# Will this change to a Trainium2 kernel pass its check?

The kernel runs 3 model parts in a row (glmedge, zamba, falcon3) on the 8 cores of one Trainium2 chip. It is written with Tile and Bass and kept as a source tree under src/, which a build step joins into one file. The check builds it, runs it in the instruction-level simulator with the race detector on, and compares the outputs with a reference. The source before the change passes.

## The change

~~~diff
--- a/src/common/sems.py
+++ b/src/common/sems.py
@@ -1,7 +1,7 @@
 from types import SimpleNamespace
 from src.common import exchange, stream
 NAMES = """
-    const_dve const_pool early angles small steps vec_pe vec_dve x0 x1 x2
+    const_dve const_pool early angles small steps wk wv vec_pe vec_dve x0 x1 x2
     prep_pe prep_dve tab_dve tab_pe tab_act own_act own_pool stat_act norm_act norm_pe bc_act
     qkv_pe qkv_act qkv_dve perm_pe v_act
     att_pe att_max att_act att_dve att_tp att_pt att_pv att_mix
--- a/src/falcon3/plan.py
+++ b/src/falcon3/plan.py
@@ -12,5 +12,5 @@
     ("part", "weights", S5 + 3264, [128, 256], BF16), ("fsum", "keys", 4096, [128, 2, 512], F32), ("fy", "keys", 8192, [128, 16, 2, 16], BF16),
 ]
 K, V, Q, WK, WV, O = (8, 9), (3, 2), (10, 0), 11, 1, (8, 9)
-FULL_K, FULL_V, FULL_Q, FULL_WK, FULL_WV, FULL_O = (32, 64), (96, 96), (64, 96), 32, 96, (64, 96)
+FULL_K, FULL_V, FULL_Q, FULL_WK, FULL_WV, FULL_O = (32, 64), (96, 96), (64, 64), 32, 96, (64, 96)
 
--- a/src/glmedge/loads.py
+++ b/src/glmedge/loads.py
@@ -1,12 +1,16 @@
 from src.common import exchange, stream
-from src.glmedge import plan
+from src.glmedge import plan, prep
 def _w(k, name):
     return k.ins["glmedge_" + name]
 def first(k):
     to = stream.view(k, plan.WKV, 2, 16, 128)
-    kv = (plan.WKV, None, [(to[:, i], _w(k, n).rearrange("(p k) c -> p k c", k=16)) for i, n in enumerate(("w_k", "w_v"))])
+    kv = [(to[:, i], _w(k, n).rearrange("(p k) c -> p k c", k=16)) for i, n in enumerate(("w_k", "w_v"))]
+    k.sp.dma_start(out=kv[0][0], in_=kv[0][1]).then_inc(k.s.wk, 16)
     to, of = stream.view(k, plan.WQ, 16, 256), _w(k, "w_q").rearrange("(p k) c -> p k c", k=16)
-    return [kv, (plan.WQ, None, [(to[:, a:a + 8, :], of[:, a:a + 8, :]) for a in (0, 8)])]
+    stream.emit(k, [(plan.WQ, None, [(to[:, a:a + 8, :], of[:, a:a + 8, :]) for a in (0, 8)])])
+    prep.fetch(k, 1)
+    k.sp.dma_start(out=kv[1][0], in_=kv[1][1]).then_inc(k.s.wv, 16)
+    prep.fetch(k, 2)
 def _columns(k, first, half, free=(None, None)):
     to, out = stream.area(k, first, 3, 2, 16, 384), []
     for i, name in enumerate(("w_gate", "w_up")):
--- a/src/glmedge/plan.py
+++ b/src/glmedge/plan.py
@@ -13,5 +13,5 @@
     ("sq", "scratch", 11776, [128, 2, 2, 128], BF16),
 ]
 WKV, WQ, WO, WGU, WD = 0, 1, 2, (3, 6), (9, 10, 0)
-FULL_WD = (32, 32, 64)
+FULL_WD = (32, 32, 32)
 
--- a/src/glmedge/prep.py
+++ b/src/glmedge/prep.py
@@ -13,14 +13,14 @@
     k.dve.wait_ge(s.angles, 32)
     for to, of in ((t.cosd, t.cosn), (t.sind, t.sinn)):
         k.dve.tensor_copy(to[:, :, 0:64].rearrange("p b (i two) -> p b i two", two=2), of[:].unsqueeze(3).to_broadcast([128, 3, 32, 2])).then_inc(s.tab_dve, 1)
-def transpose(k, b):
+def transpose(k, b, span=range(4)):
     t, s = k.t, k.s
     chunks = t.x[:, b, :].rearrange("p (q k) -> p q k", k=16)
     if b == 0:
         k.pe.wait_ge(s.const_dve, consts.IDENT)
         k.dve.wait_ge(s.tab_dve, 1)
     k.pe.wait_ge((s.x0, s.x1, s.x2)[b], 16)
-    for g in range(4):
+    for g in span:
         n, half = 4 * b + g, k.bank[g % 2][:].bitcast(BF16)
         if n >= 2:
             k.pe.wait_ge(s.prep_dve, n - 1)
@@ -37,11 +37,12 @@
     k.act.wait_ge(k.s.stat_act, b + 1)
     k.act.wait_ge(k.s.const_dve, consts.IDENT)
     norm.root(k, slice(b, b + 1), 2048, k.t.eps6, 2 * b)
-def scale_tables(k):
+def scale_tables(k, b):
     k.dve.wait_ge(k.s.tab_act, 2)
-    k.dve.wait_ge(k.s.bc_act, 3)
+    k.dve.wait_ge(k.s.bc_act, b + 1)
     for table in (k.t.cosT, k.t.sinT):
-        k.dve.tensor_tensor(out=table[:], in0=table[:], in1=k.t.bc[:, 0:3, :].rearrange("p b t -> p (b t)"), op=OP.mult).then_inc(k.s.tab_dve, 1)
+        part = table[:, b * 128:(b + 1) * 128]
+        k.dve.tensor_tensor(out=part, in0=part, in1=k.t.bc[:, b, :], op=OP.mult).then_inc(k.s.tab_dve, 1)
 def warm(k, n):
     k.pe.wait_ge(k.s.const_dve, 1)
     for _ in range(n):
--- a/src/glmedge/qkv.py
+++ b/src/glmedge/qkv.py
@@ -7,7 +7,7 @@
     x, out = t.xg[:, :, b * 128:(b + 1) * 128], ps[:, i * 128:(i + 1) * 128]
     if i == 0:
         if b == 0:
-            k.pe.wait_ge(s.full[plan.WKV], 32)
+            k.pe.wait_ge(s.wk, 16)
         elif b == 2:
             k.pe.wait_ge(s.v_act, 1)
         k.pe.wait_ge(s.prep_dve, 4 * b + 4)
@@ -17,6 +17,8 @@
         w = kv[:, 0] if i == 0 else q[:, :, i * 128 - 128:i * 128]
         matmul.run(k, out, [(w[:, c, :], x[:, c, :]) for c in range(16)])
         return
+    if b == 0:
+        k.pe.wait_ge(s.wv, 16)
     matmul.run(k, out, [(x[:, c, :], kv[:, 1, c, :]) for c in range(16)]).then_inc(s.qkv_pe, 1)
     k.act.wait_ge(s.qkv_pe, b + 1)
     if b == 2:
@@ -32,7 +34,7 @@
     k.pe.wait_ge(s.qkv_dve, 3 * b)
     k.pe.matmul(ps[:, 0:384], t.perm[:], t.raw[:, b % 2].rearrange("p i t -> p (i t)"), start=True, stop=True).then_inc(s.perm_pe, 1)
     k.dve.wait_ge(s.qkv_act, b + 1)
-    k.dve.wait_ge(s.tab_dve, 5)
+    k.dve.wait_ge(s.tab_dve, 5 + 2 * b)
     k.dve.wait_ge(s.qkv_dve, 3 * b)
     k.dve.tensor_tensor(out=t.ra[:], in0=t.raw[:, b % 2], in1=table(t.cosT), op=OP.mult).then_inc(s.qkv_dve, 1)
     k.dve.wait_ge(s.perm_pe, b + 1)
--- a/src/schedule.py
+++ b/src/schedule.py
@@ -12,40 +12,47 @@
 FRONT, REAR = (0, 1), (2, 3)
 def start(k):
     vectors.gain(k)
-    for b in range(3):
-        prep.fetch(k, b)
+    prep.fetch(k, 0)
     vectors.angles(k)
-    stream.emit(k, loads.first(k))
+    loads.first(k)
     vectors.load(k)
     for layer_loads in (loads.early, vectors.steps, loads.late, zloads.early, floads.keys, zloads.last, floads.loads, floads.last):
         stream.emit(k, layer_loads(k))
     k.act.preload_act_table_set(norm.TABLE)
     consts.emit(k)
     prep.gain(k)
+def rotary(k, b):
+    norm.spread(k, b, 5, 2 * b + 2)
+    prep.scale_tables(k, b)
+    qkv.rotate(k, b)
 def glmedge(k):
     prep.warm(k, 24)
-    for b in range(3):
-        prep.transpose(k, b)
-        prep.statistics(k, b)
+    prep.transpose(k, 0)
+    prep.statistics(k, 0)
+    prep.warm(k, 16)
+    qkv.project(k, 0, 0)
     prep.double(k)
     prep.turn_tables(k)
-    norm.spread(k, 0, 5, 6, 3)
-    prep.scale_tables(k)
-    prep.warm(k, 40)
-    for i in range(4):
-        qkv.project(k, 0, i)
+    qkv.project(k, 0, 1)
+    qkv.project(k, 0, 2)
+    prep.transpose(k, 1)
+    qkv.project(k, 0, 3)
     qkv.values(k, 0)
+    prep.statistics(k, 1)
     qkv.project(k, 1, 0)
-    qkv.rotate(k, 0)
+    rotary(k, 0)
+    prep.transpose(k, 2, FRONT)
     qkv.project(k, 1, 1)
+    prep.transpose(k, 2, REAR)
     qkv.project(k, 1, 2)
     attention.scores(k, 0)
     attention.exponents(k, 0)
     attention.divide(k, 0)
     qkv.project(k, 1, 3)
     qkv.values(k, 1)
+    prep.statistics(k, 2)
     qkv.project(k, 2, 0)
-    qkv.rotate(k, 1)
+    rotary(k, 1)
     attention.transpose(k, 0)
     qkv.project(k, 2, 1)
     attention.mix(k, 0)
@@ -56,7 +63,7 @@
     qkv.project(k, 2, 3)
     qkv.values(k, 2)
     attention.transpose(k, 1)
-    qkv.rotate(k, 2)
+    rotary(k, 2)
     attention.mix(k, 1)
     prep.own(k)
     attention.scores(k, 2)
~~~

## Review

The diff moves loads, splits the table scaling per batch and changes two threshold constants in two plan files. How does src/schedule.py order the stages around those moves before the change?

~~~text
$ cat -n src/schedule.py | sed -n '1,80p'
1	from src.common import consts, norm, outputs, stream, vectors
2	from src.common.kernel import Kernel
3	from src.glmedge import attention, down, ffn, loads, oproj, prep, qkv
4	from src.falcon3 import attend, final, keys, tokens
5	from src.falcon3 import loads as floads
6	from src.falcon3 import oproj as foproj
7	from src.falcon3 import qkv as fqkv
8	from src.zamba import conv, dt, gate, link, project, scan
9	from src.zamba import loads as zloads
10	from src.zamba import oproj as zoproj
11	from src.zamba import prep as zprep
12	FRONT, REAR = (0, 1), (2, 3)
13	def start(k):
14	    vectors.gain(k)
15	    for b in range(3):
16	        prep.fetch(k, b)
17	    vectors.angles(k)
18	    stream.emit(k, loads.first(k))
19	    vectors.load(k)
20	    for layer_loads in (loads.early, vectors.steps, loads.late, zloads.early, floads.keys, zloads.last, floads.loads, floads.last):
21	        stream.emit(k, layer_loads(k))
22	    k.act.preload_act_table_set(norm.TABLE)
23	    consts.emit(k)
24	    prep.gain(k)
25	def glmedge(k):
26	    prep.warm(k, 24)
27	    for b in range(3):
28	        prep.transpose(k, b)
29	        prep.statistics(k, b)
30	    prep.double(k)
31	    prep.turn_tables(k)
32	    norm.spread(k, 0, 5, 6, 3)
33	    prep.scale_tables(k)
34	    prep.warm(k, 40)
35	    for i in range(4):
36	        qkv.project(k, 0, i)
37	    qkv.values(k, 0)
38	    qkv.project(k, 1, 0)
39	    qkv.rotate(k, 0)
40	    qkv.project(k, 1, 1)
41	    qkv.project(k, 1, 2)
42	    attention.scores(k, 0)
43	    attention.exponents(k, 0)
44	    attention.divide(k, 0)
45	    qkv.project(k, 1, 3)
46	    qkv.values(k, 1)
47	    qkv.project(k, 2, 0)
48	    qkv.rotate(k, 1)
49	    attention.transpose(k, 0)
50	    qkv.project(k, 2, 1)
51	    attention.mix(k, 0)
52	    qkv.project(k, 2, 2)
53	    attention.scores(k, 1)
54	    attention.exponents(k, 1)
55	    attention.divide(k, 1)
56	    qkv.project(k, 2, 3)
57	    qkv.values(k, 2)
58	    attention.transpose(k, 1)
59	    qkv.rotate(k, 2)
60	    attention.mix(k, 1)
61	    prep.own(k)
62	    attention.scores(k, 2)
63	    attention.exponents(k, 2)
64	    attention.divide(k, 2)
65	    oproj.project(k, 0)
66	    attention.transpose(k, 2)
67	    attention.mix(k, 2)
68	    oproj.residual(k, 0)
69	    oproj.project(k, 1)
70	    oproj.hand_over(k, 0)
71	    oproj.residual(k, 1)
72	    oproj.project(k, 2)
73	    oproj.hand_over(k, 1)
74	    oproj.residual(k, 2)
75	    feed(k, 0, lambda: (oproj.hand_over(k, 2), oproj.tell(k)))
76	    feed(k, 1)
77	    feed(k, 2)
78	    feed(k, 3)
79	    feed(k, 4)
80	    down.project(k, 0, FRONT + REAR)
~~~

The old order is all three transposes and statistics, then one norm.spread(k, 0, 5, 6, 3) and one scale_tables, then the projections. Which waits and which PSUM banks do the functions of prep.py use?

~~~text
$ cat -n src/glmedge/prep.py | sed -n '1,75p'
1	from src.common import consts, norm, vectors
2	from src.common.types import AF, BF16, OP
3	from src.glmedge import plan
4	def fetch(k, b):
5	    sem = (k.s.x0, k.s.x1, k.s.x2)[b]
6	    k.sp.dma_start(out=k.t.x[:, b, :], in_=k.ins["glmedge_x"][b * 128:(b + 1) * 128, :]).then_inc(sem, 16)
7	def gain(k):
8	    t, s = k.t, k.s
9	    k.dve.wait_ge(s.early, 16)
10	    k.dve.tensor_copy(t.gainf[:], t.gain[:]).then_inc(s.tab_dve, 1)
11	def double(k):
12	    t, s = k.t, k.s
13	    k.dve.wait_ge(s.angles, 32)
14	    for to, of in ((t.cosd, t.cosn), (t.sind, t.sinn)):
15	        k.dve.tensor_copy(to[:, :, 0:64].rearrange("p b (i two) -> p b i two", two=2), of[:].unsqueeze(3).to_broadcast([128, 3, 32, 2])).then_inc(s.tab_dve, 1)
16	def transpose(k, b):
17	    t, s = k.t, k.s
18	    chunks = t.x[:, b, :].rearrange("p (q k) -> p q k", k=16)
19	    if b == 0:
20	        k.pe.wait_ge(s.const_dve, consts.IDENT)
21	        k.dve.wait_ge(s.tab_dve, 1)
22	    k.pe.wait_ge((s.x0, s.x1, s.x2)[b], 16)
23	    for g in range(4):
24	        n, half = 4 * b + g, k.bank[g % 2][:].bitcast(BF16)
25	        if n >= 2:
26	            k.pe.wait_ge(s.prep_dve, n - 1)
27	        for i in range(4):
28	            last = k.pe.transpose(half[:, i * 128:(i + 1) * 128], chunks[:, :, 4 * g + i], t.ident[:])
29	        last.then_inc(s.prep_pe, 1)
30	        k.dve.wait_ge(s.prep_pe, n + 1)
31	        k.dve.tensor_tensor(out=t.xg[:, 4 * g:4 * g + 4, b * 128:(b + 1) * 128], in0=half[:, 0:512].rearrange("p (i t) -> p i t", i=4),
32	                            in1=t.gainf[:, 4 * g:4 * g + 4].unsqueeze(2).to_broadcast([128, 4, 128]), op=OP.mult).then_inc(s.prep_dve, 1)
33	def statistics(k, b):
34	    k.act.wait_ge((k.s.x0, k.s.x1, k.s.x2)[b], 16)
35	    k.act.wait_ge(k.s.stat_act, b)
36	    k.act.activation(k.t.junk[:], k.t.x[:, b, :], AF.Square, accum_out=k.t.ss[:, b:b + 1]).then_inc(k.s.stat_act, 1)
37	    k.act.wait_ge(k.s.stat_act, b + 1)
38	    k.act.wait_ge(k.s.const_dve, consts.IDENT)
39	    norm.root(k, slice(b, b + 1), 2048, k.t.eps6, 2 * b)
40	def scale_tables(k):
41	    k.dve.wait_ge(k.s.tab_act, 2)
42	    k.dve.wait_ge(k.s.bc_act, 3)
43	    for table in (k.t.cosT, k.t.sinT):
44	        k.dve.tensor_tensor(out=table[:], in0=table[:], in1=k.t.bc[:, 0:3, :].rearrange("p b t -> p (b t)"), op=OP.mult).then_inc(k.s.tab_dve, 1)
45	def warm(k, n):
46	    k.pe.wait_ge(k.s.const_dve, 1)
47	    for _ in range(n):
48	        k.pe.matmul(k.bank[7][:, 0:128], k.t.ones[:], k.t.ones[:], start=True, stop=True)
49	def turn_tables(k):
50	    t, s = k.t, k.s
51	    k.pe.wait_ge(s.tab_dve, 3)
52	    for i, (bank, of, to) in enumerate(((4, t.cosd, t.cosT), (6, t.sind, t.sinT))):
53	        half = k.bank[bank][:].bitcast(BF16)
54	        for b in range(3):
55	            last = k.pe.transpose(half[:, b * 128:(b + 1) * 128], of[:, b, :], t.ident[:])
56	        last.then_inc(s.tab_pe, 1)
57	        k.act.wait_ge(s.tab_pe, i + 1)
58	        k.act.copy(to[:], half[:, 0:384]).then_inc(s.tab_act, 1)
59	def own(k):
60	    t, s, half = k.t, k.s, k.bank[5][:].bitcast(BF16)
61	    k.pe.wait_ge(s.small, vectors.SMALL)
62	    for m in range(2):
63	        for b in range(3):
64	            k.pe.transpose(half[:, m * 384 + b * 128:m * 384 + (b + 1) * 128], t.xown[:, b, m * 128:(m + 1) * 128], t.ident[:])
65	    vectors.turn(k, half[:, 768:800])
66	    k.act.wait_ge(s.vec_pe, 1)
67	    k.act.copy(t.vec[:], half[:, 768:800]).then_inc(s.own_act, 1)
68	    k.act.copy(t.xT[:], half[:, 0:768].rearrange("p (m t) -> p m t", m=2)).then_inc(s.own_act, 1)
69	    k.pool.wait_ge(s.own_act, 2)
70	    for m in range(2):
71	        k.pool.tensor_scalar(out=t.xTg[:, m, :], in0=t.xT[:, m, :], scalar1=t.vec[:, vectors.GM + m:vectors.GM + m + 1], scalar2=None, op0=OP.mult).then_inc(s.own_pool, 1)
~~~

Which banks, tiles and semaphore counts do project, values and rotate in qkv.py use?

~~~text
$ cat -n src/glmedge/qkv.py | sed -n '1,60p'
1	from src.common import consts, matmul, stream
2	from src.common.types import AF, OP
3	from src.glmedge import plan
4	def project(k, b, i):
5	    t, s, ps = k.t, k.s, k.bank[2 + b % 2]
6	    kv, q = stream.view(k, plan.WKV, 2, 16, 128), stream.view(k, plan.WQ, 16, 256)
7	    x, out = t.xg[:, :, b * 128:(b + 1) * 128], ps[:, i * 128:(i + 1) * 128]
8	    if i == 0:
9	        if b == 0:
10	            k.pe.wait_ge(s.full[plan.WKV], 32)
11	        elif b == 2:
12	            k.pe.wait_ge(s.v_act, 1)
13	        k.pe.wait_ge(s.prep_dve, 4 * b + 4)
14	    elif (i, b) == (1, 0):
15	        k.pe.wait_ge(s.full[plan.WQ], 32)
16	    if i < 3:
17	        w = kv[:, 0] if i == 0 else q[:, :, i * 128 - 128:i * 128]
18	        matmul.run(k, out, [(w[:, c, :], x[:, c, :]) for c in range(16)])
19	        return
20	    matmul.run(k, out, [(x[:, c, :], kv[:, 1, c, :]) for c in range(16)]).then_inc(s.qkv_pe, 1)
21	    k.act.wait_ge(s.qkv_pe, b + 1)
22	    if b == 2:
23	        k.act.wait_ge(s.qkv_dve, 3)
24	    k.act.copy(t.raw[:, b % 2], ps[:, 0:384].rearrange("p (i t) -> p i t", i=3)).then_inc(s.qkv_act, 1)
25	def rotate(k, b):
26	    t, s, ps = k.t, k.s, k.bank[4]
27	    three, cols = [128, 3, 128], slice(b * 128, (b + 1) * 128)
28	    table = lambda a: a[:, cols].unsqueeze(1).to_broadcast(three)
29	    k.pe.wait_ge(s.const_dve, consts.PERM)
30	    k.pe.wait_ge(s.tab_act, 2)
31	    k.pe.wait_ge(s.qkv_act, b + 1)
32	    k.pe.wait_ge(s.qkv_dve, 3 * b)
33	    k.pe.matmul(ps[:, 0:384], t.perm[:], t.raw[:, b % 2].rearrange("p i t -> p (i t)"), start=True, stop=True).then_inc(s.perm_pe, 1)
34	    k.dve.wait_ge(s.qkv_act, b + 1)
35	    k.dve.wait_ge(s.tab_dve, 5)
36	    k.dve.wait_ge(s.qkv_dve, 3 * b)
37	    k.dve.tensor_tensor(out=t.ra[:], in0=t.raw[:, b % 2], in1=table(t.cosT), op=OP.mult).then_inc(s.qkv_dve, 1)
38	    k.dve.wait_ge(s.perm_pe, b + 1)
39	    k.dve.tensor_tensor(out=t.rb[:], in0=ps[:, 0:384].rearrange("p (i t) -> p i t", i=3), in1=table(t.sinT), op=OP.mult).then_inc(s.qkv_dve, 1)
40	    k.dve.wait_ge(s.qkv_dve, 3 * b + 2)
41	    k.dve.tensor_tensor(out=t.rot[:, :, cols], in0=t.ra[:], in1=t.rb[:], op=OP.add).then_inc(s.qkv_dve, 1)
42	def values(k, b):
43	    k.act.wait_ge(k.s.norm_act, 2 * b + 2)
44	    k.act.activation(k.t.v[:, b, :], k.bank[2 + b % 2][:, 384:512], AF.Copy, scale=k.t.rs[:, b:b + 1]).then_inc(k.s.v_act, 1)
~~~

The call norm.spread(k, 0, 5, 6, 3) of src/schedule.py line 32 becomes three calls with batch b and bank argument 5. What do those arguments mean in src/common/norm.py?

~~~text
$ cat -n src/common/norm.py | sed -n '1,60p'
1	from src.common.types import AF, F32
2	TABLE = "natural_log_exp_and_others"
3	PLAN = [
4	    ("ss", "state", 13824, [128, 12], F32), ("rs", "state", 13888, [128, 12], F32), ("eight", "state", 13952, [128, 8], F32),
5	    ("bc", "state", 9216, [128, 6, 128], F32),
6	]
7	def gathered(k, n, parts, width, eps):
8	    k.act.wait_ge(k.s.norm_act, 3 * n - 3)
9	    k.act.activation(k.t.eight[:], parts, AF.Copy, accum_out=k.t.ss[:, n:n + 1]).then_inc(k.s.norm_act, 1)
10	    root(k, slice(n, n + 1), width, eps, 3 * n - 2)
11	def root(k, cols, width, eps, before):
12	    t, s = k.t, k.s
13	    k.act.wait_ge(s.norm_act, before)
14	    k.act.activation(t.rs[:, cols], t.ss[:, cols], AF.Ln, bias=eps[:], scale=1.0 / width).then_inc(s.norm_act, 1)
15	    k.act.wait_ge(s.norm_act, before + 1)
16	    k.act.activation(t.rs[:, cols], t.rs[:, cols], AF.Exp, scale=-0.5).then_inc(s.norm_act, 1)
17	def spread(k, n, bank, ready, count=1, first=0):
18	    t, s, ps = k.t, k.s, k.bank[bank][:, first:first + 128 * count]
19	    k.pe.wait_ge(s.norm_act, ready)
20	    k.pe.wait_ge(s.bc_act, n)
21	    for i in range(count):
22	        last = k.pe.matmul(ps[:, i * 128:(i + 1) * 128], t.rs[:, n + i:n + i + 1].to_broadcast([128, 128]), t.identf[:], start=True, stop=True)
23	    last.then_inc(s.norm_pe, count)
24	    k.act.wait_ge(s.norm_pe, n + count)
25	    k.act.copy(t.bc[:, n % 6:n % 6 + count, :], ps.rearrange("p (i t) -> p i t", i=count)).then_inc(s.bc_act, count)
26	def partial(k, squares, out, last=True):
27	    blocks = squares.shape[1]
28	    for m in range(blocks):
29	        ins = k.pe.matmul(out, squares[:, m, :], k.t.ones[:, 0:1], start=m == 0, stop=m == blocks - 1)
30	    if last:
31	        ins.then_inc(k.s.ss_pe, 1)
32	def attach(k, count, ps, message):
33	    k.dve.wait_ge(k.s.ss_pe, count)
34	    k.dve.tensor_copy(message.bitcast(F32), ps).then_inc(k.s.ss_dve, 1)
~~~

The calls of stream.emit in start are partly replaced by direct dma_start calls on k.sp. How does src/common/stream.py pick queues, fill counts and free waits?

~~~text
$ cat -n src/common/stream.py | sed -n '1,70p'
1	from src.common import exchange
2	from src.common.types import BF16
3	SLOTS, SLOT_BYTES, LATE = 12, 8192, 11
4	PLAN = [
5	    ("weights", "weights", 0, [128, LATE, SLOT_BYTES // 2], BF16),
6	    ("late", "gather", exchange.SPARE, [128, SLOT_BYTES // 2], BF16),
7	]
8	def view(k, slot, *dims):
9	    flat = k.t.weights[:, slot, :] if slot < LATE else k.t.late[:]
10	    n = 1
11	    for d in dims:
12	        n *= d
13	    names = " ".join(f"d{j}" for j in range(len(dims)))
14	    return flat[:, 0:n].rearrange(f"p ({names}) -> p {names}", **{f"d{j}": d for j, d in enumerate(dims)})
15	def area(k, slot, count, *dims):
16	    flat = k.t.weights[:, slot:slot + count, :].rearrange("p s c -> p (s c)")
17	    names = " ".join(f"d{j}" for j in range(len(dims)))
18	    return flat.rearrange(f"p ({names}) -> p {names}", **{f"d{j}": d for j, d in enumerate(dims)})
19	def emit(k, loads):
20	    for slot, free, parts in loads:
21	        if free is not None:
22	            k.sp.wait_ge(*free)
23	        assert len(parts) == 2
24	        for out, source in parts:
25	            k.sp.dma_start(out=out, in_=source).then_inc(k.s.full[slot], 16)
~~~

The read lines show emit adds 32 to full[slot] per load, spread uses bank 5 and bc_act, transpose uses banks 0 and 1, and rotate uses bank 4. Hazards: slot 0 thresholds, shared banks 0, 1, 4, 5 and 6, tab_dve, norm_act and bc_act counts, and engine order. Where does src/ read full counts or name slots?

~~~text
$ grep -rnE 'full\[|FULL_|s\.full|free' src
src/common/stream.py:20:    for slot, free, parts in loads:
src/common/stream.py:21:        if free is not None:
src/common/stream.py:22:            k.sp.wait_ge(*free)
src/common/stream.py:25:            k.sp.dma_start(out=out, in_=source).then_inc(k.s.full[slot], 16)
src/common/sems.py:22:    s.full = ring("full", stream.SLOTS)
src/zamba/project.py:12:            k.pe.wait_ge(s.full[plan.PG], plan.FULL_PG)
src/zamba/project.py:14:                k.pe.wait_ge(s.full[plan.V[i]], plan.FULL_V[i])
src/zamba/project.py:45:                k.pe.wait_ge(s.full[plan.Z[i]], plan.FULL_Z[i])
src/zamba/plan.py:19:FULL_PG, FULL_V, FULL_Z, FULL_O = 64, (64, 64), (64, 32), (64, 64)
src/zamba/loads.py:4:def _halves(k, slots, of, free):
src/zamba/loads.py:8:        out.append((slot, free[i], [(to[:, a:a + 4, :], of[:, 8 * i + a:8 * i + a + 4, :]) for a in (0, 4)]))
src/zamba/oproj.py:8:            k.pe.wait_ge(s.full[plan.O[i]], plan.FULL_O[i])
src/glmedge/down.py:8:            k.pe.wait_ge(s.full[plan.WD[i]], plan.FULL_WD[i])
src/glmedge/plan.py:16:FULL_WD = (32, 32, 64)
src/glmedge/ffn.py:17:        k.pe.wait_ge(s.full[plan.WGU[half] + up], 32)
src/glmedge/loads.py:10:def _columns(k, first, half, free=(None, None)):
src/glmedge/loads.py:14:        out.append((first + i, free[i], [(to[:, i, a:a + 8, :], of[:, a:a + 8, :]) for a in (0, 8)]))
src/glmedge/loads.py:22:    for i, free in enumerate((None, None, (k.s.qkv_pe, 3))):
src/glmedge/loads.py:24:        out.append((plan.WD[i], free, [(to[:, j], of[:, 2 * i + j]) for j in range(2)]))
src/glmedge/qkv.py:10:            k.pe.wait_ge(s.full[plan.WKV], 32)
src/glmedge/qkv.py:15:        k.pe.wait_ge(s.full[plan.WQ], 32)
src/glmedge/oproj.py:11:        k.pe.wait_ge(s.full[plan.WO], 32)
src/falcon3/plan.py:15:FULL_K, FULL_V, FULL_Q, FULL_WK, FULL_WV, FULL_O = (32, 64), (96, 96), (64, 96), 32, 96, (64, 96)
src/falcon3/loads.py:3:def _cache(k, slots, name, free):
src/falcon3/loads.py:8:        out.append((slot, free[i], [(to[:, a:a + 4, :], of[:, a:a + 4, :]) for a in (0, 4)]))
src/falcon3/loads.py:19:    for slot, name, free in ((plan.WK, "w_k", None), (plan.WV, "w_v", used)):
src/falcon3/loads.py:21:        out.append((slot, free, [(to[:, a:a + 8, :], w(name)[:, a:a + 8, :]) for a in (0, 8)]))
src/falcon3/attend.py:42:        k.pe.wait_ge(s.full[plan.V[i]], plan.FULL_V[i])
src/falcon3/qkv.py:24:        k.pe.wait_ge(s.full[plan.Q[i]], plan.FULL_Q[i])
src/falcon3/qkv.py:25:    k.pe.wait_ge(s.full[plan.WK], plan.FULL_WK)
src/falcon3/qkv.py:26:    k.pe.wait_ge(s.full[plan.WV], plan.FULL_WV)
src/falcon3/oproj.py:8:        k.pe.wait_ge(s.full[plan.O[i]], plan.FULL_O[i])
src/falcon3/keys.py:10:        k.pe.wait_ge(s.full[plan.K[i]], plan.FULL_K[i])
~~~

The grep gives three slot 0 thresholds in view: qkv.py line 10, FULL_WD[2] in glmedge/plan.py line 16 and FULL_Q[1] in falcon3/plan.py line 15. Does zamba/plan.py assign slot 0 to any load?

~~~text
$ cat -n src/zamba/plan.py | sed -n '1,25p'
1	from src.common.types import BF16, F32
2	PLAN = [
3	    ("diag", "scratch", 0, [128, 5, 4, 128], BF16), ("sz", "scratch", 2048, [128, 2, 512], BF16),
4	    ("zs", "gather", 20576, [128, 2, 512], BF16),
5	    ("skipv", "scratch", 4096, [128, 512], BF16),
6	    ("u", "scratch", 5120, [128, 5, 388], BF16), ("pz", "scratch", 5120, [128, 4, 512], BF16),
7	    ("uT", "scratch", 9216, [128, 4, 384], BF16), ("pg", "scratch", 12288, [64, 2, 384], BF16), ("link", "scratch", 13824, [128, 3, 384], BF16),
8	    ("vd", "scratch", 16128, [128, 3, 512], BF16), ("ez", "scratch", 19200, [128, 2, 512], BF16),
9	    ("ga", "state", 0, [128, 512], BF16), ("gg", "state", 1024, [128, 512], BF16), ("gq", "state", 2048, [128, 4, 128], BF16),
10	    ("zy", "state", 3072, [128, 2, 128], F32), ("nrun", "state", 4096, [128, 384], BF16), ("th", "state", 4864, [128, 512], BF16),
11	    ("dx", "state", 5888, [128, 3, 8], F32), ("dl", "state", 5984, [128, 3, 8], F32), ("dt", "state", 6080, [128, 3, 8], F32),
12	    ("dh", "state", 6176, [128, 3, 8], F32), ("da", "state", 6272, [128, 3, 8], F32), ("dr", "state", 6368, [128, 3, 8], F32),
13	    ("split", "state", 6464, [128, 2, 3, 24], BF16), ("ea", "state", 6752, [128, 8], F32), ("skip", "state", 6784, [128, 4], BF16),
14	    ("go", "state", 6816, [128, 4], BF16), ("run", "state", 6848, [128, 384], BF16),
15	    ("mg", "message", 0, [128, 2, 4, 128], BF16),
16	    ("x3", "message", 12928, [128, 2, 384], BF16),
17	]
18	PG, V, Z, O = 2, (1, 3), (4, 5), (6, 7)
19	FULL_PG, FULL_V, FULL_Z, FULL_O = 64, (64, 64), (64, 32), (64, 64)
~~~

Line 18 of zamba/plan.py names slots 1 to 7 and not slot 0. What free waits guard the later load of slot 0 in glmedge/loads.py?

~~~text
$ cat -n src/glmedge/loads.py | sed -n '1,40p'
1	from src.common import exchange, stream
2	from src.glmedge import plan
3	def _w(k, name):
4	    return k.ins["glmedge_" + name]
5	def first(k):
6	    to = stream.view(k, plan.WKV, 2, 16, 128)
7	    kv = (plan.WKV, None, [(to[:, i], _w(k, n).rearrange("(p k) c -> p k c", k=16)) for i, n in enumerate(("w_k", "w_v"))])
8	    to, of = stream.view(k, plan.WQ, 16, 256), _w(k, "w_q").rearrange("(p k) c -> p k c", k=16)
9	    return [kv, (plan.WQ, None, [(to[:, a:a + 8, :], of[:, a:a + 8, :]) for a in (0, 8)])]
10	def _columns(k, first, half, free=(None, None)):
11	    to, out = stream.area(k, first, 3, 2, 16, 384), []
12	    for i, name in enumerate(("w_gate", "w_up")):
13	        of = _w(k, name).rearrange("(k p) c -> p k c", p=128)[:, :, 384 * half:384 * half + 384]
14	        out.append((first + i, free[i], [(to[:, i, a:a + 8, :], of[:, a:a + 8, :]) for a in (0, 8)]))
15	    return out
16	def early(k):
17	    to, of = stream.view(k, plan.WO, 16, 256), _w(k, "w_o").rearrange("(k p) c -> p k c", p=128)
18	    return [(plan.WO, None, [(to[:, a:a + 8, :], of[:, a:a + 8, :]) for a in (0, 8)])] + _columns(k, plan.WGU[0], 0, (None, (k.s.recv[exchange.MIX][0], 16)))
19	def late(k):
20	    k.sp.wait_ge(k.s.recv[exchange.X1][2], 16)
21	    out, of = _columns(k, plan.WGU[1], 1), _w(k, "w_down").rearrange("(j p) c -> p j c", p=128)
22	    for i, free in enumerate((None, None, (k.s.qkv_pe, 3))):
23	        to = stream.view(k, plan.WD[i], 2, 2048)
24	        out.append((plan.WD[i], free, [(to[:, j], of[:, 2 * i + j]) for j in range(2)]))
25	    return out
~~~

Line 22 of glmedge/loads.py makes the slot 0 load of w_down wait for qkv_pe at 3, the count after the last value projection. Where is the Falcon load of slot 0?

~~~text
$ cat -n src/falcon3/loads.py | sed -n '1,40p'
1	from src.common import exchange, stream
2	from src.falcon3 import plan
3	def _cache(k, slots, name, free):
4	    out = []
5	    for i, slot in enumerate(slots):
6	        of = k.ins["falcon3_" + name][8 * i:8 * i + 8].rearrange("b o (s two) e -> s (b o) (two e)", two=2)
7	        to = stream.view(k, slot, 8, 512)
8	        out.append((slot, free[i], [(to[:, a:a + 4, :], of[:, a:a + 4, :]) for a in (0, 4)]))
9	    return out
10	def keys(k):
11	    k.sp.wait_ge(k.s.recv[exchange.X2][2], 16)
12	    return _cache(k, plan.K, "k_past", (None, (k.s.down_pe, 12)))
13	def loads(k):
14	    s, w = k.s, lambda name: k.ins["falcon3_" + name].rearrange("(k p) c -> p k c", p=128)
15	    out, used = [], (s.zp_pe, 3)
16	    for i, slot in enumerate(plan.Q):
17	        to = stream.view(k, slot, 8, 512)
18	        out.append((slot, None, [(to[:, a:a + 4, :], w("w_q")[:, 8 * i + a:8 * i + a + 4, :]) for a in (0, 4)]))
19	    for slot, name, free in ((plan.WK, "w_k", None), (plan.WV, "w_v", used)):
20	        to = stream.view(k, slot, 16, 256)
21	        out.append((slot, free, [(to[:, a:a + 8, :], w(name)[:, a:a + 8, :]) for a in (0, 8)]))
22	    return out + _cache(k, plan.V, "v_past", (None, None))
23	def last(k):
24	    out, w = [], k.ins["falcon3_w_o"].rearrange("(k p) c -> p k c", p=128)
25	    for i, slot in enumerate(plan.O):
26	        to = stream.view(k, slot, 2, 2048)
27	        out.append((slot, ((k.s.kt_pe, 16), (k.s.x3_here, 16))[i], [(to[:, a], w[:, 2 * i + a, :]) for a in (0, 1)]))
28	    return out
~~~

Slot 0 is loaded in glmedge/loads.py line 24 and falcon3/loads.py line 18, 32 each, so 32 and 64 after the change. Which banks, engines and counts does attention.py use for scores, exponents, transpose and mix?

~~~text
$ cat -n src/glmedge/attention.py | sed -n '1,80p'
1	from src.common import consts, exchange, softmax
2	from src.common.types import BF16
3	from src.glmedge import plan
4	def scores(k, b):
5	    t, s, n = k.t, k.s, (b + 1) * 128
6	    if b == 0:
7	        k.pe.wait_ge(s.const_pool, consts.MASKS)
8	        k.pe.wait_ge(s.tab_act, 2)
9	    k.pe.wait_ge(s.qkv_dve, 3 * b + 3)
10	    for h in range(2):
11	        ps, u = k.bank[6 + h], 2 * b + h
12	        if b > 0:
13	            k.pe.wait_ge(s.att_act, u - 1)
14	        k.pe.matmul(ps[:, :n], t.rot[:, 1 + h, b * 128:(b + 1) * 128], t.rot[:, 0, :n], start=True, stop=False)
15	        k.pe.matmul(ps[:, n - 128:n], t.ident[:], t.mask[:], start=False, stop=True).then_inc(s.att_pe, 1)
16	def exponents(k, b):
17	    t, s, n, two = k.t, k.s, (b + 1) * 128, slice(2 * b, 2 * b + 2)
18	    k.dve.wait_ge(s.att_pe, 2 * b + 2)
19	    softmax.shift(k, k.psum[:, 6:8, 0:n], [t.stat[:, i, two] for i in range(4)], plan.SCALE, s.att_max, 2 * b)
20	    k.act.wait_ge(s.att_max, 2 * b + 2)
21	    for u in (2 * b, 2 * b + 1):
22	        softmax.exponent(k, t.p[:, u, :n], k.bank[6 + u % 2][:, :n], t.stat[:, 1, u:u + 1], t.stat[:, 2, u:u + 1], plan.SCALE).then_inc(s.att_act, 1)
23	def divide(k, b):
24	    t, s, n, two = k.t, k.s, (b + 1) * 128, slice(2 * b, 2 * b + 2)
25	    k.dve.wait_ge(s.att_act, 2 * b + 2)
26	    rows = [(t.p[:, u, :n], t.stat[:, 3, u:u + 1]) for u in (2 * b, 2 * b + 1)]
27	    softmax.divide(k, rows, [t.stat[:, i, two] for i in range(4)], s.att_dve, 3 * b)
28	def transpose(k, b):
29	    t, s, half = k.t, k.s, k.bank[0][:].bitcast(BF16)
30	    k.pe.wait_ge(s.prep_dve, 12)
31	    k.pe.wait_ge(s.att_pt, b)
32	    for h in range(2):
33	        k.pe.wait_ge(s.att_dve, 3 * b + h + 2)
34	        for r in range(b + 1):
35	            last = k.pe.transpose(half[:, h * 384 + r * 128:h * 384 + (r + 1) * 128], t.p[:, 2 * b + h, r * 128:(r + 1) * 128], t.ident[:])
36	    last.then_inc(s.att_tp, 1)
37	    k.act.wait_ge(s.att_tp, b + 1)
38	    k.act.copy(t.pT[:, :, 0:b + 1, b * 128:(b + 1) * 128], half[:, 0:768].rearrange("p (h r t) -> p h r t", h=2, r=3)[:, :, 0:b + 1, :]).then_inc(s.att_pt, 1)
39	def mix(k, b):
40	    t, s, ps = k.t, k.s, k.bank[1]
41	    k.pe.wait_ge(s.v_act, b + 1)
42	    k.pe.wait_ge(s.att_mix, b)
43	    k.pe.wait_ge(s.att_pt, b + 1)
44	    for h in range(2):
45	        for r in range(b + 1):
46	            last = k.pe.matmul(ps[:, h * 128:(h + 1) * 128], t.v[:, r, :], t.pT[:, h, r, b * 128:(b + 1) * 128], start=r == 0, stop=r == b)
47	    last.then_inc(s.att_pv, 1)
48	    k.act.wait_ge(s.att_pv, b + 1)
49	    k.act.copy(t.m_mix[:, b, :], ps[:, 0:256]).then_inc(s.att_mix, 1)
50	    k.pool.wait_ge(s.att_mix, b + 1)
51	    exchange.send(k, exchange.MIX, b, t.m_mix[:, b, :], s.sent)
~~~

attention.py uses banks 6, 7, 0 and 1. prep.own line 60 uses bank 5 without a bc_act wait, after the moved spread of batch 2. Which PE waits in src/common could order own after the ACT copy of spread?

~~~text
$ grep -rnE 'pe\.wait_ge' src/common
src/common/norm.py:19:    k.pe.wait_ge(s.norm_act, ready)
src/common/norm.py:20:    k.pe.wait_ge(s.bc_act, n)
src/common/partial.py:9:            k.pe.wait_ge(act if before % 2 == 0 else dve, before // 2 + 1)
src/common/vectors.py:34:    k.pe.wait_ge(k.s.small, SMALL)
~~~

The split of scale_tables raises tab_dve from 5 to 9 in all. Which lines of src/ name tab_dve, bc_act, norm_act or stat_act?

~~~text
$ grep -rnE 'tab_dve|bc_act|norm_act|stat_act' src
src/common/norm.py:8:    k.act.wait_ge(k.s.norm_act, 3 * n - 3)
src/common/norm.py:9:    k.act.activation(k.t.eight[:], parts, AF.Copy, accum_out=k.t.ss[:, n:n + 1]).then_inc(k.s.norm_act, 1)
src/common/norm.py:13:    k.act.wait_ge(s.norm_act, before)
src/common/norm.py:14:    k.act.activation(t.rs[:, cols], t.ss[:, cols], AF.Ln, bias=eps[:], scale=1.0 / width).then_inc(s.norm_act, 1)
src/common/norm.py:15:    k.act.wait_ge(s.norm_act, before + 1)
src/common/norm.py:16:    k.act.activation(t.rs[:, cols], t.rs[:, cols], AF.Exp, scale=-0.5).then_inc(s.norm_act, 1)
src/common/norm.py:19:    k.pe.wait_ge(s.norm_act, ready)
src/common/norm.py:20:    k.pe.wait_ge(s.bc_act, n)
src/common/norm.py:25:    k.act.copy(t.bc[:, n % 6:n % 6 + count, :], ps.rearrange("p (i t) -> p i t", i=count)).then_inc(s.bc_act, count)
src/common/sems.py:5:    prep_pe prep_dve tab_dve tab_pe tab_act own_act own_pool stat_act norm_act norm_pe bc_act
src/zamba/project.py:36:    k.dve.wait_ge(s.bc_act, 7 + b)
src/zamba/dt.py:14:    k.dve.wait_ge(s.norm_act, 24)
src/zamba/gate.py:31:        k.pe.wait_ge(s.bc_act, 9)
src/zamba/gate.py:34:        k.pe.wait_ge(s.bc_act, 10)
src/zamba/oproj.py:32:    k.dve.wait_ge(s.bc_act, 10 + b)
src/glmedge/down.py:47:    k.pe.wait_ge(k.s.bc_act, (7, 7, 9)[b])
src/glmedge/ffn.py:34:    k.dve.wait_ge(s.bc_act, 4 + b)
src/glmedge/qkv.py:35:    k.dve.wait_ge(s.tab_dve, 5)
src/glmedge/qkv.py:43:    k.act.wait_ge(k.s.norm_act, 2 * b + 2)
src/glmedge/prep.py:10:    k.dve.tensor_copy(t.gainf[:], t.gain[:]).then_inc(s.tab_dve, 1)
src/glmedge/prep.py:15:        k.dve.tensor_copy(to[:, :, 0:64].rearrange("p b (i two) -> p b i two", two=2), of[:].unsqueeze(3).to_broadcast([128, 3, 32, 2])).then_inc(s.tab_dve, 1)
src/glmedge/prep.py:21:        k.dve.wait_ge(s.tab_dve, 1)
src/glmedge/prep.py:35:    k.act.wait_ge(k.s.stat_act, b)
src/glmedge/prep.py:36:    k.act.activation(k.t.junk[:], k.t.x[:, b, :], AF.Square, accum_out=k.t.ss[:, b:b + 1]).then_inc(k.s.stat_act, 1)
src/glmedge/prep.py:37:    k.act.wait_ge(k.s.stat_act, b + 1)
src/glmedge/prep.py:42:    k.dve.wait_ge(k.s.bc_act, 3)
src/glmedge/prep.py:44:        k.dve.tensor_tensor(out=table[:], in0=table[:], in1=k.t.bc[:, 0:3, :].rearrange("p b t -> p (b t)"), op=OP.mult).then_inc(k.s.tab_dve, 1)
src/glmedge/prep.py:51:    k.pe.wait_ge(s.tab_dve, 3)
~~~

The grep over src/ lists the bc_act waits; none stands in glmedge/prep.py own, and the src/common grep shows a PE wait only on small in vectors.turn. tab_dve reaches 5, 7 and 9 with matching waits. Does the check report bank 5 as unordered between PE in own and ACT in the batch 2 spread?

## Verdict

1. Slot 0: w_k and w_v now count on wk and wv. The remaining loads are WD[2] (glmedge/loads.py 24) and Q[1] (falcon3/loads.py 18), so 32 and 64 match; zamba/plan.py 18 has no slot 0. Closed.
2. tab_dve: 1 + 2, then 2 per batch, gives 5, 7, 9, as rotate now waits. norm_act and bc_act stay in ACT order (norm.py 13-25). Closed.
3. Banks 0, 1: transpose waits prep_dve n-1, attention.transpose waits 12. Bank 4: rotate waits tab_act 2 and qkv_dve 3b. Banks 6, 7: scores waits tab_act 2. Closed.
4. Bank 5: the old spread of three batches was copied by ACT before scale_tables (bc_act 3), hence before rotate and scores(0) through qkv_dve. Now spread(2) stands in rotary(2), just before mix(1) and own. Its ACT copy reads bank 5 columns 0 to 127. own (prep.py 60-64) has PE write bank 5 after waiting on small alone. The waits of rotate(2) (qkv_act 3, qkv_dve 6) and mix(1) (v_act 2, att_mix 1, att_pt 2) are met by work ahead of that copy. Nothing orders the write after the read.
5. This risk weighs most: data race on bank 5.

Forecast: data race.

## The check

~~~text
tile_stack_glmedge_zamba_falcon3.py: 41 modules, 1573 lines
E   concourse.bass_interp.WorkerRaceCondition: Worker process crashed during simulation: 1 (exit code 1), 2 (exit code 1), 3 (exit code 1), 4 (exit code 1), 5 (exit code 1), 6 (exit code 1), 7 (exit code 1), 8 (exit code 1)
E   Worker 1 raised bass_rust.PsumBankConflict: PSUM bank conflict (core 0): PE WRITE(psum) and the earlier Activation READ(psum) both use PSUM bank 5, partitions 0-31, and nothing orders them: the earlier instruction is Activation instruction #27 and engine PE is only synchronized with Activation instructions through #26. Two engines may not access one 2048-byte PSUM bank within the same 32-partition quadrant at the same time, reads included and whether or not their bytes overlap (here partitions 0-127 on Activation and 0-127 on PE): the bank is one single-ported RAM per partition and the hardware does not arbitrate. On trn2 the NEFF runs to completion and NRT reports TRAINIUM_NC_ERROR_TYPE_PSUM_COLLISION (NRT_EXEC_COMPLETED_WITH_ERR, code 1004), a colliding read can return corrupted data and a colliding Activation or DVE write is mostly dropped; measured for every pairing of a PE write, an Activation read or write and a DVE read or write in one block, clean across quadrants and across banks. Order the two with a semaphore wait, or put them on different banks. (neuron-cc's scheduler
E   Prior Instruction I-843 : ACT TensorCopy wait:S[norm_pe]>=3 out=[dt.float32@timed_kernel/bc_124_set+256:[[768, 128], [1, 128]]] in=[dt.float32@psum_set+2560:[[4096, 128], [1, 128]]]  update:S[bc_act]++1 layer=timed_kernel
E   Current Instruction I-873 :  PE Matmult wait:S[small]>=256 out=[dt.bfloat16@psum_set+5120:[[8192, 128], [1, 128]]] in=[dt.bfloat16@timed_kernel/ident_101_set:[[128, 128], [1, 128]], dt.bfloat16@timed_kernel/xown_120_set:[[768, 128], [1, 128]]] start_tensor_calc=True stop_tensor_calc=True is_transpose=True tile_size=(128, 128) tile_position=(0, 0)  layer=timed_kernel
E   Prior READ AP: PhysicalAccessPattern(ap=[[4096, 128], [1, 128]], offset=2560, dtype=dt.float32, dynamic_ap_info=None, memref='psum', memsetref='psum_set', shape_register=None, bass_ap=None)
E   Current WRITE AP: PhysicalAccessPattern(ap=[[8192, 128], [1, 128]], offset=5120, dtype=dt.bfloat16, dynamic_ap_info=None, memref='psum', memsetref='psum_set', shape_register=None, bass_ap=None)
E   Prior Instruction Traceback:
E     File "test_sim_stack_glmedge_zamba_falcon3.py", line 1161, in test_tile_stack_glmedge_zamba_falcon3
E       _rtest()
E     File "test_sim_stack_glmedge_zamba_falcon3.py", line 867, in test_tile_stack_glmedge_zamba_falcon3
E       _ret = tile_stack_glmedge_zamba_falcon3_kernel(tc, ins, outs)
E     File "src/main.py:16, in tile_stack_glmedge_zamba_falcon3_kernel
E       schedule__run(tc, ins, outs)
E     File "src/schedule.py:218, in schedule__run
E       schedule__glmedge(k)
E     File "src/schedule.py:66, in schedule__glmedge
E       schedule__rotary(k, 2)
E     File "src/schedule.py:25, in schedule__rotary
E       common_norm__spread(k, b, 5, 2 * b + 2)
E     File "src/common/norm.py:25, in common_norm__spread
E       k.act.copy(t.bc[:, n % 6:n % 6 + count, :], ps.rearrange("p (i t) -> p i t", i=count)).then_inc(s.bc_act, count)
E   Current Instruction Traceback:
E     File "test_sim_stack_glmedge_zamba_falcon3.py", line 1161, in test_tile_stack_glmedge_zamba_falcon3
E       _rtest()
E     File "test_sim_stack_glmedge_zamba_falcon3.py", line 867, in test_tile_stack_glmedge_zamba_falcon3
E       _ret = tile_stack_glmedge_zamba_falcon3_kernel(tc, ins, outs)
E     File "src/main.py:16, in tile_stack_glmedge_zamba_falcon3_kernel
E       schedule__run(tc, ins, outs)
E     File "src/schedule.py:218, in schedule__run
E       schedule__glmedge(k)
E     File "src/schedule.py:68, in schedule__glmedge
E       glmedge_prep__own(k)
E     File "src/glmedge/prep.py:65, in glmedge_prep__own
E       k.pe.transpose(half[:, m * 384 + b * 128:m * 384 + (b + 1) * 128], t.xown[:, b, m * 128:(m + 1) * 128], t.ident[:])
E   (The other workers' errors are in this exception's `raised`, and on stderr.)
1 failed
~~~

## Finding the cause

The output answers yes: PE in own (I-873, waiting small >= 256) and ACT in spread (I-843, waiting norm_pe >= 3) meet on bank 5. Does a PE wait for bc_act at 3 in prep.own order them and let the whole check pass?

The message names a PSUM bank conflict: ACT's copy in src/common/norm.py line 25, called by rotary(k, 2), reads bank 5, and PE's transpose in prep.own writes bank 5 after waiting on small alone. PE is synchronized only through ACT instruction 26, and the copy is 27. Before the change, one spread of three batches raised bc_act to 3; scale_tables waited for it on DVE, and scores(0) on PE waited for the rotated result through qkv_dve, so own came after the copy. The change split the spread, and its line rotary(k, 2) in src/schedule.py puts the last copy behind attention.transpose(k, 1), whose att_pt is the latest ACT count that PE waits for before own. mix(k, 1) adds no wait for the copy. The increment bc_act = 3 marks the end of that copy, so a PE wait for it puts the write in own after the copy.

~~~diff
--- a/src/glmedge/prep.py
+++ b/src/glmedge/prep.py
@@ -60,6 +60,7 @@
 def own(k):
     t, s, half = k.t, k.s, k.bank[5][:].bitcast(BF16)
     k.pe.wait_ge(s.small, vectors.SMALL)
+    k.pe.wait_ge(s.bc_act, 3)
     for m in range(2):
         for b in range(3):
             k.pe.transpose(half[:, m * 384 + b * 128:m * 384 + (b + 1) * 128], t.xown[:, b, m * 128:(m + 1) * 128], t.ident[:])
~~~

The conflict on bank 5 should disappear, because PE writes only after the copy of batch 2. No cycle arises: the copy needs norm_pe 3, which PE gives before own. The check likely passes, with the slot 0 thresholds and tab_dve counts matching.

~~~text
tile_stack_glmedge_zamba_falcon3.py: 41 modules, 1574 lines
Relative error of output 0 in the simulator: 4.443e-03
Relative error of output 1 in the simulator: 6.790e-03
Relative error of output 2 in the simulator: 7.848e-03
1 passed
~~~

## Why

The change split norm.spread by batch and put the batch 2 call into rotary(k, 2) in src/schedule.py, after attention.transpose(k, 1). Its ACT copy reads PSUM bank 5 into bc. In src/glmedge/prep.py, own had PE write bank 5 after waiting on small alone, and the PE waits of rotate(2) and mix(1) were met by work ahead of that copy. The first run raised PsumBankConflict on this pair. A PE wait for bc_act at 3 in own was the sole edit between the two runs, and the second passed.

Before the change and in the version that passed, waits ordered PE's bank 5 write in own after the ACT copy that raised bc_act to 3; in the version that failed, none did.

Read before the verdict: src/schedule.py:1-80, src/glmedge/prep.py:1-75, src/glmedge/qkv.py:1-60, src/common/norm.py:1-60, src/common/stream.py:1-70, src/zamba/plan.py:1-25, src/glmedge/loads.py:1-40, src/falcon3/loads.py:1-40, src/glmedge/attention.py:1-80.
